# Will this change to a Trainium2 kernel pass its check?

The kernel runs 3 model parts in a row (mamba780, stable3, mt5d) on the 8 cores of one Trainium2 chip. It is written with Tile and Bass and kept as a source tree under src/, which a build step joins into one file. The check builds it, runs it in the instruction-level simulator with the race detector on, and compares the outputs with a reference. The source before the change passes.

## The change

~~~diff
--- a/src/common/exchange.py
+++ b/src/common/exchange.py
@@ -4,20 +4,24 @@
     def __init__(self, k, stack, shapes):
         inbox, outbox = k.arena.frame("inbox"), k.fixed
         self.k = k
-        self.got = {n: inbox.tile("in_" + n, [s[0], CORES, *s[1:]], d) for n, (s, d) in shapes.items()}
-        self.mine = {n: outbox.tile("out_" + n, list(s), d) for n, (s, d) in shapes.items()}
+        self.mine = {n: outbox.tile("out_" + n, list(s), d) for n, (s, d, _) in shapes.items()}
+        self.got = {n: inbox.tile("in_" + n, list(s) if trade else [s[0], CORES, *s[1:]], d) for n, (s, d, trade) in shapes.items()}
         self.cc = stack.enter_context(k.tc.collective(replica_groups=GROUP, shared_outs=[t[:] for t in self.got.values()], sems=len(shapes) + 1))
         *sems, self.local = self.cc.sems
         self.sem = dict(zip(shapes, sems))
         self.sent = 0
-    def gather(self, name):
+    def _send(self, name, **pattern):
         mine, got = self.mine[name], self.got[name]
-        free = " ".join("abcd"[: len(mine.shape) - 1])
-        n = self.cc.remote_dma_broadcast_einops(got[:], mine[:], remote_sem=self.sem[name], local_sem=self.local,
-                                                repeat=f"R p {free} -> S p R {free}")
+        n = self.cc.remote_dma_broadcast_einops(got[:], mine[:], remote_sem=self.sem[name], local_sem=self.local, **pattern)
         self.sent += self.k.nc.gpsimd.remote_dma_broadcast_local_sem_inc
         self.cc.wait_inc(self.sem[name], n, acquire=[got[:]])
         return got
+    def gather(self, name):
+        free = " ".join("abcd"[: len(self.mine[name].shape) - 1])
+        return self._send(name, repeat=f"R p {free} -> S p R {free}")
+    def trade(self, name):
+        free = " ".join("abcd"[: len(self.mine[name].shape) - 2])
+        return self._send(name, rearrange=f"R p S {free} -> S p R {free}")
     def finish(self):
         self.cc.wait_inc(self.local, self.sent, acquire_for_writing=[t[:] for t in self.mine.values()], block_collective=True)
 
--- a/src/common/kern.py
+++ b/src/common/kern.py
@@ -1,9 +1,11 @@
 from src.common.arena import Arena
+from src.common.stream import Stream
 class Kern:
     def __init__(self, tc, ins, outs, stack):
         self.tc, self.nc, self.ins, self.outs = tc, tc.nc, ins, outs
         self.arena = Arena(tc, stack)
         self.pid = tc.nc.partition_id()
+        self.stream = Stream(self)
         self.fixed = self.arena.frame("fixed")
     def bank(self, number, name, shape, dtype):
         return self.arena.bank(number, name, shape, dtype)
--- /dev/null
+++ b/src/common/stream.py
@@ -0,0 +1,14 @@
+from concourse import mybir
+WAIT = mybir.DependencyInfo(mybir.DependencyClass.Sync, mybir.DependencyReason.DATA)
+class Stream:
+    def __init__(self, k):
+        self.k, self.gate = k, None
+    def load(self, dst, src):
+        ins = self.k.nc.sync.dma_start(out=dst, in_=src)
+        if self.gate is not None:
+            self.k.tc.add_manual_dep(ins.ins, self.gate.ins.name, WAIT, reason="the stream pauses for an exchange")
+            self.gate = None
+        return ins
+    def hold(self, ins):
+        self.gate = ins
+
--- a/src/main.py
+++ b/src/main.py
@@ -2,12 +2,13 @@
 from src.common.kern import Kern
 from src.schedule import run
 ALL = ("core_a", "core_b", "hbm")
-BY_COLUMN = ("mamba780_w_z", "mamba780_w_dt", "mamba780_w_o", "stable3_w_q", "stable3_w_k", "stable3_w_v", "mt5d_w_gate", "mt5d_w_up")
+BY_COLUMN = ("mamba780_w_z", "mamba780_w_dt", "stable3_w_q", "stable3_w_k", "stable3_w_v", "mt5d_w_gate", "mt5d_w_up")
 BY_ENTRY = ("mamba780_dt_bias", "mamba780_a_log", "mamba780_skip", "mamba780_g_o")
 BY_HEAD = ("stable3_k_past", "stable3_v_past")
 def input_shard_spec():
     spec = {name: (None, ALL) for name in BY_COLUMN}
     spec |= {name: (ALL,) for name in BY_ENTRY}
+    spec["mamba780_w_o"] = (ALL, None)
     return spec | {name: (None, ALL, None, None) for name in BY_HEAD}
 def tile_stack_mamba780_stable3_mt5d_kernel(tc, ins, outs):
     with ExitStack() as stack:
--- a/src/mamba780/config.py
+++ b/src/mamba780/config.py
@@ -12,5 +12,6 @@
 EPS = 1e-5
 COLS = D // 8
 CUT = 64
+MIX = COLS // 2 + 1
 MSG = COLS // 2 + 4
 
--- a/src/mamba780/conv.py
+++ b/src/mamba780/conv.py
@@ -1,6 +1,6 @@
 from src.common.pe import chain
 from src.common.types import F4, FN, OP, P
-from src.mamba780.config import T, TAPS
+from src.mamba780.config import NCH, T, TAPS
 def silu2(k, out, x, th):
     k.nc.scalar.activation(th, x, FN.Tanh, scale=0.5)
     k.nc.vector.scalar_tensor_tensor(out, th, 1.0, x, OP.add, OP.mult)
@@ -12,4 +12,6 @@
     silu2(k, m.uS[:, part, :], ps[:], m.th[:, part, :])
 def gate(k, m):
     silu2(k, m.zS[:], m.z[:], m.zth[:])
+    for i in range(NCH):
+        k.nc.gpsimd.tensor_scalar(m.zG[:, i, :], m.zS[:, i, :], m.g_o_col[:, i : i + 1], None, OP.mult)
 
--- a/src/mamba780/load.py
+++ b/src/mamba780/load.py
@@ -3,15 +3,15 @@
 from src.common.types import BF, P
 from src.mamba780.config import KT, NCH, NU, OWN, TAPS, WIDE
 def load_x(k, m):
-    k.nc.sync.dma_start(out=m.x[:], in_=k.ins["mamba780_x"][:, :])
+    k.stream.load(m.x[:], k.ins["mamba780_x"][:, :])
 def load_weights(k, m):
-    nc, ins = k.nc, k.ins
-    nc.sync.dma_start(out=m.w_dt[:], in_=ins["mamba780_w_dt"].rearrange("(p j) n -> p j n", j=KT))
+    load, ins = k.stream.load, k.ins
+    load(m.w_dt[:], ins["mamba780_w_dt"].rearrange("(p j) n -> p j n", j=KT))
     wu = ins["mamba780_w_u"].rearrange("(p j) n -> p j n", j=KT)
-    nc.sync.dma_start(out=m.w_u[:, :, OWN:], in_=wu[:, :, WIDE:])
-    nc.sync.dma_start(out=m.w_u[:, :, 0:OWN], in_=wu[:, :, bass.ds(k.pid * OWN, OWN)])
-    nc.sync.dma_start(out=m.w_z[:], in_=ins["mamba780_w_z"].rearrange("(p j) n -> p j n", j=KT))
-    nc.sync.dma_start(out=m.w_o[:], in_=ins["mamba780_w_o"].rearrange("(c p) n -> p c n", p=P))
+    load(m.w_u[:, :, OWN:], wu[:, :, WIDE:])
+    load(m.w_u[:, :, 0:OWN], wu[:, :, bass.ds(k.pid * OWN, OWN)])
+    load(m.w_z[:], ins["mamba780_w_z"].rearrange("(p j) n -> p j n", j=KT))
+    load(m.w_o[:], ins["mamba780_w_o"].rearrange("(c p) n -> p c n", p=P))
 def load_small(k, m):
     act, ins, w = k.nc.scalar, k.ins, m.work
     m.g_a = w.tile("g_a", [P, KT], BF)
@@ -21,7 +21,7 @@
     m.taps = w.tile("taps", [TAPS, NU * P], BF)
     act.dma_start(out=m.taps[:, OWN:], in_=ins["mamba780_taps"][:, WIDE:])
     act.dma_start(out=m.taps[:, 0:OWN], in_=ins["mamba780_taps"][:, bass.ds(k.pid * OWN, OWN)])
-    m.skip = row_to_all(k, w, "skip", ins["mamba780_skip"], BF, queue=act)
+    m.skip = row_to_all(k, w, "skip", ins["mamba780_skip"], BF)
     m.g_o = w.tile("g_o", [NCH, P], BF)
-    act.dma_start(out=m.g_o[:], in_=ins["mamba780_g_o"].rearrange("(c p) -> c p", p=P))
+    k.nc.gpsimd.dma_start(out=m.g_o[:], in_=ins["mamba780_g_o"].rearrange("(c p) -> c p", p=P))
 
--- a/src/mamba780/mix.py
+++ b/src/mamba780/mix.py
@@ -1,6 +1,6 @@
 from src.common.pe import chain, flip
-from src.common.types import BF, F4, FN, OP, P
-from src.mamba780.config import HE, NCH, OWN, OWN_HEADS, T
+from src.common.types import BF, CORES, F4, FN, OP, P
+from src.mamba780.config import COLS, HE, NCH, OWN_HEADS, T
 def link(k, m):
     ps = k.bank(1, "link_ps", [P, T], F4)
     k.nc.tensor.matmul(ps[:], lhsT=m.uS[:, NCH, :], rhs=m.uS[:, NCH + 1, :], start=True, stop=True)
@@ -13,21 +13,24 @@
     m.val = m.work.tile("val", [T, OWN_HEADS, HE], BF)
     k.nc.vector.tensor_tensor(m.val[:], vt[:].rearrange("t c (b e) -> t (c b) e", e=HE), m.dt_half[:].unsqueeze(2).to_broadcast([T, OWN_HEADS, HE]), OP.mult)
 def mix(k, m, msg):
-    nc, w = k.nc, m.work
+    nc = k.nc
     pm = k.bank(2, "mix_ps", [P, NCH, T], F4)
     for i in range(NCH):
         for b in range(2):
             h = 2 * i + b
             nc.tensor.matmul(pm[b * HE : (b + 1) * HE, i, :], lhsT=m.val[:, h, :], rhs=m.faded[:, h, :], start=True, stop=False)
         nc.tensor.matmul(pm[:, i, :], lhsT=m.diag_skip[:, i, :], rhs=m.uS[:, i, :], start=False, stop=True)
-    mix_bf = w.tile("mix_bf", [P, NCH, T], BF)
-    nc.vector.scalar_tensor_tensor(mix_bf[:], pm[:], 0.5, m.zS[:], OP.mult, OP.mult)
-    sq = w.tile("mix_sq", [P, NCH, T], BF)
-    nc.scalar.activation(sq[:], mix_bf[:], FN.Square)
+    nc.vector.scalar_tensor_tensor(m.mixG[:], pm[:], 0.5, m.zG[:], OP.mult, OP.mult)
+    nc.vector.scalar_tensor_tensor(m.mix[:], pm[:], 0.5, m.zS[:], OP.mult, OP.mult)
+    sq = m.work.tile("mix_sq", [P, NCH, T], BF)
+    nc.scalar.activation(sq[:], m.mix[:], FN.Square)
+    for g in range(4):
+        ps = k.bank((0, 1, 5, 7)[g], f"part_ps{g}", [T, 2, COLS], F4)
+        cols = slice(2 * g * COLS, (2 * g + 2) * COLS)
+        chain(nc, ps[:].rearrange("t a n -> t (a n)"), ((m.mixG[:, i, :], m.w_o[:, i, cols]) for i in range(NCH)))
+        out = msg[:, 2 * g : 2 * g + 2, 0 : COLS // 2].bitcast(BF)
+        (nc.scalar.copy if g % 2 else nc.vector.tensor_copy)(out, ps[:])
     ss = k.bank(3, "mix_ss", [T, 1], F4)
     chain(nc, ss[:], ((sq[:, i, :], k.consts.ones[:, 0:1]) for i in range(NCH)))
-    out = msg[:, 0 : OWN // 2].bitcast(BF).rearrange("p (c t) -> p c t", t=T)
-    for i in range(NCH):
-        nc.vector.tensor_scalar(out[:, i, :], mix_bf[:, i, :], m.g_o_col[:, i : i + 1], None, OP.mult)
-    nc.vector.tensor_copy(msg[:, OWN // 2 :], ss[:])
+    nc.vector.tensor_copy(msg[:, :, COLS // 2], ss[:].to_broadcast([T, CORES]))
 
--- a/src/mamba780/out.py
+++ b/src/mamba780/out.py
@@ -2,15 +2,14 @@
 from src.common.norms import rsqrt_mean
 from src.common.pe import chain
 from src.common.types import AX, BF, CORES, F4, FN, OP
-from src.mamba780.config import COLS, CUT, EPS, NCH, OWN, T, WIDE
-def out(k, m, every, msg):
+from src.mamba780.config import COLS, CUT, EPS, T, WIDE
+def out(k, m, got, msg):
     nc, w = k.nc, m.work
     ss = w.tile("mix_total", [T, 1], F4)
-    nc.vector.tensor_reduce(ss[:], every[:, :, OWN // 2 :].rearrange("p r one -> p (r one)"), AX.X, OP.add)
+    first = nc.vector.tensor_reduce(ss[:], got[:, :, COLS // 2], AX.X, OP.add)
     rstd = rsqrt_mean(k, w, "mix", ss[:], WIDE, EPS)
     py = k.bank(2, "y0_ps", [T, COLS], F4)
-    blocks = [(r, i) for r in range(CORES) for i in range(NCH)]
-    chain(nc, py[:], ((every[:, r, i * T // 2 : (i + 1) * T // 2].bitcast(BF), m.w_o[:, b, :]) for b, (r, i) in enumerate(blocks)))
+    chain(nc, py[:], ((k.consts.ident[:], got[:, r, 0 : COLS // 2].bitcast(BF)) for r in range(CORES)))
     y = msg[:, 0 : COLS // 2].bitcast(BF)
     junk = w.tile("y0_junk", [T, COLS], BF)
     for i, (at, n) in enumerate(((0, CUT), (CUT, COLS - CUT))):
@@ -18,4 +17,5 @@
         nc.vector.scalar_tensor_tensor(y[:, part], py[:, part], rstd[:], m.x[:, bass.ds(k.pid * COLS + at, n)], OP.mult, OP.add,
                                        accum_out=msg[:, COLS // 2 + i : COLS // 2 + i + 1])
         nc.scalar.activation(junk[:, part], y[:, part], FN.Square, accum_out=msg[:, COLS // 2 + 2 + i : COLS // 2 + 3 + i])
+    return first
 
--- a/src/mamba780/plan.py
+++ b/src/mamba780/plan.py
@@ -1,5 +1,5 @@
 from src.common.types import BF, F4, P
-from src.mamba780.config import COLS, D, KT, NCH, NU, OWN, OWN_HEADS, T, TAPS, WIDE
+from src.mamba780.config import D, KT, NCH, NU, OWN, OWN_HEADS, T, TAPS
 class Mamba:
     pass
 def plan(k):
@@ -16,10 +16,13 @@
     m.th = f.tile("conv_th", [P, NU, T], F4)
     m.zth = f.tile("gate_th", [P, NCH, T], F4)
     m.x = b.tile("x", [T, D], BF)
-    m.w_o = b.tile("w_o", [P, WIDE // P, COLS], BF)
+    m.w_o = b.tile("w_o", [P, NCH, D], BF)
     m.uS = b.tile("uS", [P, NU, T], BF)
     m.zS = b.tile("zS", [P, NCH, T], F4)
     m.fade = b.tile("fade", [P, OWN_HEADS, T], BF)
+    m.zG = b.tile("zG", [P, NCH, T], F4)
+    m.mix = b.tile("mix_bf", [P, NCH, T], BF)
+    m.mixG = b.tile("mix_g", [P, NCH, T], BF)
     m.faded = b.tile("faded", [P, OWN_HEADS, T], BF)
     m.diag_skip = b.tile("diag_skip", [P, NCH, P], BF)
     return m
--- a/src/mamba780/project.py
+++ b/src/mamba780/project.py
@@ -10,8 +10,9 @@
         chain(k.nc, ps[:, n, :], ((m.w_u[:, j, i * P : (i + 1) * P], m.hT[:, j, :]) for j in range(KT)))
     part = slice(blocks[0], blocks[-1] + 1)
     copy(m.uT[:, part, TAPS - 1 :], ps[:])
-def project_z(k, m):
-    m.z = k.bank(6, "z_ps", [P, NCH, T], F4)
-    for i in range(NCH):
+def project_z(k, m, blocks):
+    if 0 in blocks:
+        m.z = k.bank(6, "z_ps", [P, NCH, T], F4)
+    for i in blocks:
         chain(k.nc, m.z[:, i, :], ((m.w_z[:, j, i * P : (i + 1) * P], m.hT[:, j, :]) for j in range(KT)))
 
--- a/src/mt5d/load.py
+++ b/src/mt5d/load.py
@@ -7,10 +7,9 @@
     for i, name in enumerate(("g_a", "g_c", "g_m")):
         k.nc.gpsimd.dma_start(out=d.gains[i * NK : (i + 1) * NK, :], in_=k.ins["mt5d_" + name].rearrange("(j p) -> j p", p=P))
 def load_weights(k, d, parts):
-    nc, ins = k.nc, k.ins
     heads = bass.ds(d.mine * P, P)
     def rows(tile, name, cols=slice(None)):
-        nc.sync.dma_start(out=tile[:], in_=ins["mt5d_" + name].rearrange("(j p) n -> p j n", p=P)[:, :, cols])
+        k.stream.load(tile[:], k.ins["mt5d_" + name].rearrange("(j p) n -> p j n", p=P)[:, :, cols])
     for tile, name in parts:
         rows(tile, name, heads if tile.shape[2] == P else slice(None))
 def gain_columns(k, d):
--- a/src/schedule.py
+++ b/src/schedule.py
@@ -1,7 +1,7 @@
 from src.common.consts import Consts
 from src.common.exchange import Exchange
 from src.common.tables import LOGS, TANH, switch
-from src.common.types import BF, ENG, F4, P
+from src.common.types import BF, CORES, ENG, F4, P
 from src.mamba780 import config as mc
 from src.mamba780 import conv, decay, mix, norm, out, project, small
 from src.mamba780 import load as m_load
@@ -18,47 +18,47 @@
 from src.stable3 import plan as s_plan
 from src.stable3 import project as s_project
 MESSAGES = {
-    "mix": ((mc.T, mc.OWN // 2 + 1), F4),
-    "y0": ((mc.T, mc.MSG), F4),
-    "heads": ((sc.E, sc.OWN_HEADS, sc.B), BF),
-    "y1a": ((P, sc.B), BF),
-    "y1r": ((sc.B, sc.COLS_R), BF),
-    "self": ((P, dc.B), BF),
-    "cross": ((P, dc.B), BF),
-    "hidden": ((P, dc.NH * dc.B), BF),
-    "y2": ((dc.B, P), BF),
+    "mix": ((mc.T, CORES, mc.MIX), F4, True),
+    "y0": ((mc.T, mc.MSG), F4, False),
+    "heads": ((sc.E, sc.OWN_HEADS, sc.B), BF, False),
+    "y1a": ((P, sc.B), BF, False),
+    "y1r": ((sc.B, sc.COLS_R), BF, False),
+    "self": ((P, dc.B), BF, False),
+    "cross": ((P, dc.B), BF, False),
+    "hidden": ((P, dc.NH * dc.B), BF, False),
+    "y2": ((dc.B, P), BF, False),
 }
 def run(k, stack):
     k.x = x = Exchange(k, stack, MESSAGES)
     stack.enter_context(k.tc.manual_schedule(engines={ENG.PE, ENG.DVE, ENG.Activation, ENG.SP}))
     m, s = m_plan(k), s_plan.plan(k)
+    switch(k, LOGS)
     m_load.load_x(k, m)
     m_load.load_small(k, m)
-    switch(k, LOGS)
     m_load.load_weights(k, m)
-    s_load.load_weights(k, s)
+    s_load.load_weights(k, s, 0)
     k.consts = Consts(k)
     decay.triangles(k, m)
     s_load.load_small(k, s)
+    fold.gains(k, s)
     mamba(k, m, x)
-    s_plan.plan_cache(k, s)
-    s_load.load_keys(k, s)
     fold.bias(k, s, 0)
     fold.fold(k, s, 0)
-    out.out(k, m, x.got["mix"], x.mine["y0"])
+    k.stream.hold(out.out(k, m, x.got["mix"], x.mine["y0"]))
+    s_load.load_weights(k, s, 1)
     y0 = x.gather("y0")
+    s_plan.plan_cache(k, s)
     s_plan.plan_vals(k, s, 5)
-    s_load.load_vals(k, s, 0)
     fold.bias(k, s, 1)
     fold.fold(k, s, 1)
     stable(k, s, x, y0)
     decoder(k, s, x)
     x.finish()
 def mamba(k, m, x):
+    norm.norm(k, m)
+    project.project_dt(k, m)
     small.columns(k, m)
-    norm.norm(k, m)
     small.diagonals(k, m)
-    project.project_dt(k, m)
     decay.steps(k, m)
     k.nc.vector.memset(m.uT[:, :, 0 : mc.TAPS - 1], 0.0)
     project.project_u(k, m, (3, 4), 1, k.nc.scalar.copy)
@@ -66,32 +66,37 @@
     conv.conv(k, m, (3, 4), 3)
     mix.link(k, m)
     project.project_u(k, m, (0, 1, 2), 2, k.nc.vector.tensor_copy)
+    project.project_z(k, m, (0,))
     conv.conv(k, m, (0, 1, 2), 4)
-    project.project_z(k, m)
+    project.project_z(k, m, (1, 2))
+    conv.gate(k, m)
     mix.values(k, m)
-    conv.gate(k, m)
     switch(k, LOGS)
     mix.mix(k, m, x.mine["mix"])
-    x.gather("mix")
+    x.trade("mix")
 def stable(k, s, x, y0):
-    fold.bias(k, s, 2)
-    fold.fold(k, s, 2)
     s_norm.weights(k, s)
     soft.masks(k, s)
     scores.prepare(k, s)
-    keys.turn_keys(k, s, range(0, 12))
-    s_norm.norm(k, s, y0)
+    k.stream.hold(s_norm.norm(k, s, y0))
+    s_load.load_weights(k, s, 2)
+    s_load.load_keys(k, s)
+    s_load.load_vals(k, s, 0)
     s_norm.rows(k, s, y0)
     s_project.project(k, s, 0)
     s_project.rotate(k, s, 0)
     s_project.project(k, s, 1)
     scores.queries(k, s)
-    s_project.project(k, s, 2)
+    fold.bias(k, s, 2)
+    fold.fold(k, s, 2)
     s_project.rotate(k, s, 1)
     s_project.new_scores(k, s)
+    keys.turn_keys(k, s, range(0, scores.PER))
+    s_project.project(k, s, 2)
     s_plan.plan_late(k, s)
     for g in range(scores.BANKS):
-        keys.turn_keys(k, s, range(max(12, g * scores.PER), (g + 1) * scores.PER))
+        if g:
+            keys.turn_keys(k, s, range(g * scores.PER, (g + 1) * scores.PER), (6, 7, 3, 4))
         scores.scores(k, s, g)
     s_plan.plan_vals(k, s, 3)
     s_load.load_vals(k, s, 5)
--- a/src/stable3/fold.py
+++ b/src/stable3/fold.py
@@ -1,5 +1,5 @@
 from src.common.pe import chain
-from src.common.types import F4, OP, P
+from src.common.types import F4, FN, OP, P
 from src.stable3.config import B, NA, NB, OWN
 def blocks(s, i):
     return [s.wA[:, i, j, :] for j in range(NA)] + [s.wB[:, i, j, :] for j in range(NB)]
@@ -8,10 +8,14 @@
     every = blocks(s, i) + [s.wC[:, i, j, :] for j in range(NA)]
     chain(k.nc, ps[:], ((s.bias[:, c : c + 1].to_broadcast([P, B]), w) for c, w in enumerate(every)))
     k.nc.scalar.copy(s.bw[:, i, :], ps[:])
+def gains(k, s):
+    s.gain_f = k.fixed.tile("s_gain_f", [P, NA + NB + NA], F4)
+    k.nc.gpsimd.tensor_copy(s.gain_f[:], s.gain[:])
 def fold(k, s, i):
+    nc, gain = k.nc, s.gain_f
     for c, w in enumerate(blocks(s, i)):
-        k.nc.vector.tensor_scalar(w, w, s.gain[:, c : c + 1], None, OP.mult)
+        nc.scalar.activation(w, w, FN.Copy, scale=gain[:, c : c + 1])
         if c < NA:
             at = NA + NB + c
-            k.nc.vector.scalar_tensor_tensor(w, s.wC[:, i, c, :], s.gain[:, at : at + 1], w, OP.mult, OP.add)
+            nc.vector.scalar_tensor_tensor(w, s.wC[:, i, c, :], gain[:, at : at + 1], w, OP.mult, OP.add)
 
--- a/src/stable3/keys.py
+++ b/src/stable3/keys.py
@@ -4,9 +4,9 @@
 PER = KEY_CHUNK // 2
 def turned(s, i):
     return s.keys[i // PER][:].rearrange("p (a c n) -> p a c n", a=PER, c=BLOCKS)[:, i % PER, :, :]
-def turn_keys(k, s, pairs):
+def turn_keys(k, s, pairs, banks=(6, 7)):
     for i in pairs:
-        ps = k.bank(6 + i % 2, f"kT_ps{i}", [P, BLOCKS, P], BF)
+        ps = k.bank(banks[i % len(banks)], f"kT_ps{i}", [P, BLOCKS, P], BF)
         pair = turned(s, i)
         for c in range(BLOCKS):
             flip(k, ps[:, c, :], pair[:, c, :])
--- a/src/stable3/load.py
+++ b/src/stable3/load.py
@@ -15,25 +15,23 @@
     s.bias, s.gain = cols
     s.cos = row_to_all(k, f, "cos", ins["stable3_cos"][0, :], BF, rows=B)
     s.sin = row_to_all(k, f, "sin", ins["stable3_sin"][0, :], BF, rows=B)
-def load_weights(k, s):
-    nc, ins = k.nc, k.ins
-    for i, name in enumerate("qkv"):
-        w = ins["stable3_w_" + name]
-        nc.sync.dma_start(out=s.wA[:, i, :, :], in_=w[0:START_B, :].rearrange("(p s) n -> p s n", s=NA))
-        nc.sync.dma_start(out=s.wB[:, i, :, :], in_=w[START_B:START_C, :].rearrange("(p s) n -> p s n", s=NB))
-        nc.sync.dma_start(out=s.wC[:, i, :, :], in_=w[START_C:D, :].rearrange("(p s) n -> p s n", s=NA))
+def load_weights(k, s, i):
+    w = k.ins["stable3_w_" + "qkv"[i]]
+    k.stream.load(s.wA[:, i, :, :], w[0:START_B, :].rearrange("(p s) n -> p s n", s=NA))
+    k.stream.load(s.wB[:, i, :, :], w[START_B:START_C, :].rearrange("(p s) n -> p s n", s=NB))
+    k.stream.load(s.wC[:, i, :, :], w[START_C:D, :].rearrange("(p s) n -> p s n", s=NA))
 def load_keys(k, s):
     src = k.ins["stable3_k_past"].rearrange("b h (sh sl) e -> (h sh) b (sl e)", sl=SLO)
     for i, t in enumerate(s.keys):
         b = i * KEY_CHUNK
-        k.nc.sync.dma_start(out=t[:].rearrange("p (b n) -> p b n", b=KEY_CHUNK), in_=src[:, b : b + KEY_CHUNK, :])
+        k.stream.load(t[:].rearrange("p (b n) -> p b n", b=KEY_CHUNK), src[:, b : b + KEY_CHUNK, :])
 def load_vals(k, s, first):
     src = k.ins["stable3_v_past"].rearrange("(g a) h (sh sl) e -> (a h sh) g (sl e)", a=TWO, sl=VLO)
     for i in range(first, len(s.vals)):
         t, g = s.vals[i], i * VAL_CHUNK
-        k.nc.sync.dma_start(out=t[:, 0 : VAL_CHUNK * VLO * E].rearrange("p (g n) -> p g n", g=VAL_CHUNK), in_=src[:, g : g + VAL_CHUNK, :])
+        k.stream.load(t[:, 0 : VAL_CHUNK * VLO * E].rearrange("p (g n) -> p g n", g=VAL_CHUNK), src[:, g : g + VAL_CHUNK, :])
 def load_out(k, s, which):
     w = k.ins["stable3_w_o"].rearrange("(h e) n -> e h n", e=E)
     first, n, at = {"a": (k.pid * COLS_A, COLS_A, 0), "r": (k.pid * COLS_R + START_R, COLS_R, COLS_A)}[which]
-    k.nc.sync.dma_start(out=s.w_o[:, :, at : at + n], in_=w[:, :, bass.ds(first, n)])
+    k.stream.load(s.w_o[:, :, at : at + n], w[:, :, bass.ds(first, n)])
 
--- a/src/stable3/norm.py
+++ b/src/stable3/norm.py
@@ -12,7 +12,7 @@
     nc, w = k.nc, s.work
     sums = y0[:, :, COLS // 2 :].rearrange("t r (c a) -> t r c a", a=2)
     part = w.tile("s_parts", [T, CORES, 2, 2], F4)
-    nc.vector.tensor_tensor(part[:], sums, s.counts[:], OP.mult)
+    first = nc.vector.tensor_tensor(part[:], sums, s.counts[:], OP.mult)
     mean = w.tile("s_mean", [T, 2], F4)
     nc.vector.tensor_reduce(mean[:], part[:].rearrange("t r c a -> t c r a"), AX.XY, OP.add)
     sq = w.tile("s_sq", [T, 1], F4)
@@ -29,6 +29,7 @@
         for i in range(4):
             flip(k, ps[:, i, :], split[4 * g + i])
         (nc.scalar.copy if g == 1 else nc.vector.tensor_copy)(s.xT[:, 4 * g : 4 * g + 4, :], ps[:, :, FIRST:])
+    return first
 def rows(k, s, y0):
     nc = k.nc
     rows = y0[:, :, 0 : COLS // 2].bitcast(BF)
--- a/src/stable3/scores.py
+++ b/src/stable3/scores.py
@@ -32,13 +32,13 @@
             u0, n = todo[mine[0]][1], len(mine)
             nc.tensor.matmul(ps[:, j, u0 * OWN_HEADS : (u0 + n) * OWN_HEADS], lhsT=kT[:, c, :],
                              rhs=s.q[:, mine[0] : mine[0] + n, :, i], start=False, stop=j == PER - 1 and c == BLOCKS - 1)
-    half = PER // 2
-    nc.vector.tensor_copy(s.s_sb[:, g * PER : g * PER + half, :], ps[:, 0:half, :])
-    nc.scalar.copy(s.s_sb[:, g * PER + half : (g + 1) * PER, :], ps[:, half:, :])
+    (nc.scalar.copy if g == 1 else nc.vector.tensor_copy)(s.s_sb[:, g * PER : (g + 1) * PER, :], ps[:])
 def by_sequence(k, s):
-    s.t = k.bank(2, "t_ps", [B, OWN_HEADS, SLO, SHI], F4)
+    s.t = []
     cols = s.s_sb[:].rearrange("p a (x l h) -> p (a x) l h", l=SLO, h=OWN_HEADS)
     for h in range(OWN_HEADS):
+        ps = k.bank((2, 3, 4, 6)[h], f"t_ps{h}", [B, SLO, P], F4)
         for sl in range(SLO):
-            k.nc.tensor.matmul(s.t[:, h, sl, :], lhsT=cols[:, :, sl, h], rhs=k.consts.ident_f[:, h * SHI : (h + 1) * SHI], start=True, stop=True)
+            k.nc.tensor.transpose(ps[:, sl, :], cols[:, :, sl, h], k.consts.ident_f[:])
+        s.t.append(ps[:, :, h * SHI : (h + 1) * SHI])
 
--- a/src/stable3/soft.py
+++ b/src/stable3/soft.py
@@ -5,27 +5,21 @@
 def soft(k, s):
     nc, w = k.nc, s.late
     col = [B, OWN_HEADS]
-    top = w.tile("s_top", col, F4)
-    nc.vector.tensor_reduce(top[:], s.t[:].rearrange("b h l x -> b h (l x)"), AX.X, OP.max)
-    nc.vector.tensor_tensor(top[:], top[:], s.s_new[:], OP.max)
-    low = w.tile("s_low", col, F4)
-    nc.vector.tensor_scalar(low[:], top[:], -SCALE, None, OP.mult)
-    gap = w.tile("s_gap", col, F4)
+    top, low, gap, total, fresh, inv = (w.tile("s_" + n, col, F4) for n in ("top", "low", "gap", "sum", "fresh", "inv"))
+    prob = w.tile("s_prob", [B, OWN_HEADS, SLO, SHI], F4)
+    for h in range(OWN_HEADS):
+        one = slice(h, h + 1)
+        nc.vector.tensor_reduce(top[:, one], s.t[h], AX.XY, OP.max)
+        nc.vector.tensor_tensor(top[:, one], top[:, one], s.s_new[:, one], OP.max)
+        nc.vector.tensor_scalar(low[:, one], top[:, one], -SCALE, None, OP.mult)
+        nc.scalar.activation(prob[:, h, :, :], s.t[h], FN.Exp, bias=low[:, one], scale=SCALE, accum_out=total[:, one])
     nc.vector.tensor_tensor(gap[:], s.s_new[:], top[:], OP.subtract)
-    prob = w.tile("s_prob", [B, OWN_HEADS, SLO * SHI], F4)
-    total = w.tile("s_sum", col, F4)
-    for h in range(OWN_HEADS):
-        nc.scalar.activation(prob[:, h, :], s.t[:, h, :, :].rearrange("b l x -> b (l x)"), FN.Exp, bias=low[:, h : h + 1], scale=SCALE, accum_out=total[:, h : h + 1])
-    fresh = w.tile("s_fresh", col, F4)
     nc.scalar.activation(fresh[:], gap[:], FN.Exp, scale=SCALE)
     nc.vector.tensor_tensor(total[:], total[:], fresh[:], OP.add)
-    inv = w.tile("s_inv", col, F4)
     nc.vector.reciprocal(inv[:], total[:])
-    s.fresh = w.tile("s_fresh_normed", col, F4)
-    nc.vector.tensor_tensor(s.fresh[:], fresh[:], inv[:], OP.mult)
     normed = w.tile("s_normed", [B, VLO, OWN_HEADS, VHI], BF)
     for h in range(OWN_HEADS):
-        src = prob[:, h, :].rearrange("b (l v two) -> b two l v", l=SLO, two=2)
+        src = prob[:, h, :, :].rearrange("b l (v two) -> b two l v", two=2)
         dst = normed[:, :, h, :].rearrange("b (two l) v -> b two l v", two=2)
         if h % 2:
             nc.scalar.activation(dst, src, FN.Copy, scale=inv[:, h : h + 1])
@@ -35,13 +29,12 @@
     for a in range(TWO):
         for sl in range(VLO):
             flip(k, ps[a * 64 : a * 64 + 64, sl, :, :].rearrange("p g a -> p (g a)"), normed[:, sl, :, :].rearrange("b h x -> b (h x)"))
+    s.fresh = w.tile("s_fresh_normed", col, F4)
+    nc.vector.tensor_tensor(s.fresh[:], fresh[:], inv[:], OP.mult)
+    pT = w.tile("pT", [P, TWO, VLO, G], BF)
+    nc.vector.tensor_copy(pT[:].rearrange("p a l g -> p l g a"), ps[:])
     for n in range(TWO * OWN_HEADS):
-        a = n // OWN_HEADS
-        mask = s.p_mask[:, n : n + 1]
-        if n % 2:
-            nc.scalar.activation(s.p[:, n, :, :], ps[:, :, :, a], FN.Copy, scale=mask)
-        else:
-            nc.vector.tensor_scalar(s.p[:, n, :, :], ps[:, :, :, a], mask, None, OP.mult)
+        nc.vector.tensor_scalar(s.p[:, n, :, :], pT[:, n // OWN_HEADS, :, :], s.p_mask[:, n : n + 1], None, OP.mult)
 def masks(k, s):
     s.p_mask = k.fixed.tile("p_mask", [P, TWO * OWN_HEADS], F4)
     t = s.p_mask[:]
~~~

## Review

Nothing has been run yet. The change moves w_o to rows, adds a trade exchange, a Stream with a manual dependency and new tiles. kern.py imports from src/common/arena.py. How does it place tiles and banks?

~~~text
$ grep -rnE .+ src/common/arena.py
1:from math import prod
2:from src.common.types import SIZE
3:KB = 1024
4:BANK = 2 * KB
5:SIZES = {"keys": 60 * KB, "vals": 60 * KB + 128, "proj": 37 * KB + 512, "inbox": 28 * KB, "fixed": 22 * KB}
6:LIMIT = 212_800
7:REGIONS = {name: sum(list(SIZES.values())[:i]) for i, name in enumerate(SIZES)}
8:assert sum(SIZES.values()) <= LIMIT
9:class Frame:
10:    def __init__(self, arena, region, skip=0):
11:        self.arena, self.region = arena, region
12:        self.base, self.size = REGIONS[region], SIZES[region]
13:        self.top = skip
14:    def tile(self, name, shape, dtype):
15:        at = self.top
16:        self.top += -(-prod(shape[1:]) * SIZE[dtype] // 32) * 32
17:        assert self.top <= self.size, f"region {self.region}: {name} ends at {self.top} of {self.size}"
18:        return self.arena.sbuf.tile(shape, dtype, name=name, offset=self.base + at)
19:class Arena:
20:    def __init__(self, tc, stack):
21:        self.sbuf = stack.enter_context(tc.sbuf_pool(name="arena", bufs=1))
22:        self.psum = stack.enter_context(tc.psum_pool(name="banks", bufs=1))
23:    def frame(self, region, skip=0):
24:        return Frame(self, region, skip)
25:    def bank(self, number, name, shape, dtype):
26:        return self.psum.tile(shape, dtype, name=name, offset=number * BANK)
~~~

Frame.tile fixes offsets by region with sizes in arena.py line 5 and a size assertion at line 17; bank maps a number to a 2 KB offset. What does the schedule order, in the attention tail and the decoder?

~~~text
$ cat -n src/schedule.py | sed -n '76,137p'
76	def stable(k, s, x, y0):
77	    fold.bias(k, s, 2)
78	    fold.fold(k, s, 2)
79	    s_norm.weights(k, s)
80	    soft.masks(k, s)
81	    scores.prepare(k, s)
82	    keys.turn_keys(k, s, range(0, 12))
83	    s_norm.norm(k, s, y0)
84	    s_norm.rows(k, s, y0)
85	    s_project.project(k, s, 0)
86	    s_project.rotate(k, s, 0)
87	    s_project.project(k, s, 1)
88	    scores.queries(k, s)
89	    s_project.project(k, s, 2)
90	    s_project.rotate(k, s, 1)
91	    s_project.new_scores(k, s)
92	    s_plan.plan_late(k, s)
93	    for g in range(scores.BANKS):
94	        keys.turn_keys(k, s, range(max(12, g * scores.PER), (g + 1) * scores.PER))
95	        scores.scores(k, s, g)
96	    s_plan.plan_vals(k, s, 3)
97	    s_load.load_vals(k, s, 5)
98	    s_load.load_out(k, s, "a")
99	    scores.by_sequence(k, s)
100	    soft.soft(k, s)
101	    values.new_values(k, s)
102	    values.pads(k, s)
103	    values.values(k, s, x.mine["heads"][:])
104	def decoder(k, s, x):
105	    d = d_plan.plan(k)
106	    d_load.load_small(k, d)
107	    d_load.load_weights(k, d, ((d.w_q, "w_q"), (d.w_k, "w_k"), (d.w_v, "w_v"), (d.mem, "mem"), (d.w_ck, "w_ck"), (d.w_cv, "w_cv")))
108	    d_load.load_weights(k, d, ((d.w_o, "w_o"), (d.w_cq, "w_cq"), (d.w_co, "w_co")))
109	    s_load.load_out(k, s, "r")
110	    d_load.load_weights(k, d, ((d.w_gate, "w_gate"), (d.w_up, "w_up"), (d.w_down, "w_down")))
111	    heads = x.gather("heads")
112	    d_plan.plan_work(k, d)
113	    attend.mask(k, d)
114	    d_load.gain_columns(k, d)
115	    s_out.out_a(k, s, heads, x.mine["y1a"])
116	    y1 = x.gather("y1a")
117	    d_load.fold(k, d, 0, (d.w_q, d.w_k, d.w_v))
118	    x0 = y1[:, 0 : dc.NK, :]
119	    attend.self_attend(k, d, x0, x.mine["self"])
120	    mixed = x.gather("self")
121	    memory.turn(k, d)
122	    memory.keys(k, d)
123	    d_load.fold(k, d, 1, (d.w_cq,))
124	    x1, x1b = attend.project_back(k, d, "a", mixed, d.w_o, x0)
125	    memory.values(k, d)
126	    attend.cross_attend(k, d, x1, x1b, x.mine["cross"])
127	    mixed = x.gather("cross")
128	    d_load.fold(k, d, 2, (d.w_gate, d.w_up))
129	    x2, x2b = attend.project_back(k, d, "c", mixed, d.w_co, x1)
130	    ffn.hidden(k, d, x2, x2b, x.mine["hidden"], lambda: switch(k, TANH))
131	    every = x.gather("hidden")
132	    s_out.out_r(k, s, heads, x.mine["y1r"])
133	    s_out.rows_a(k, d.work, y1)
134	    ffn.down(k, d, every, x.mine["y2"])
135	    y2 = x.gather("y2")
136	    s_out.rows_r(k, x.gather("y1r"))
137	    ffn.store(k, y2)
~~~

The tail keeps by_sequence, soft, values and the decoder in the old order. The new tiles need room, and the weights and caches of stable3 lie in the same arena. Which regions and skips do plan, plan_cache, plan_vals and plan_late take?

~~~text
$ cat -n src/stable3/plan.py | sed -n '1,35p'
1	from src.common.types import BF, F4, P
2	from src.mamba780.config import T
3	from src.stable3.config import B, COLS_A, COLS_R, D, E, G, HEADS, KEY_CHUNK, NA, NB, OWN, OWN_HEADS, PAD, PAIRS, SLO, TWO, UNITS, VAL_CHUNK, VLO
4	EARLY = 44_416
5	class Stable:
6	    pass
7	def plan(k):
8	    s = Stable()
9	    proj, early = k.arena.frame("proj"), k.arena.frame("vals", skip=EARLY)
10	    s.work = early
11	    s.wA = proj.tile("wA", [P, 3, NA, OWN], BF)
12	    s.wB = proj.tile("wB", [P, 3, NB, OWN], BF)
13	    s.wC = proj.tile("wC", [P, 3, NA, OWN], BF)
14	    s.bw = k.fixed.tile("s_bw", [B, 3, OWN], F4)
15	    s.x = k.fixed.tile("s_x", [T, D], BF)
16	    s.xn = early.tile("s_xn", [T, D - 1024], BF)
17	    s.xT = early.tile("s_xT", [P, NA + NB, B], BF)
18	    s.qkv = k.fixed.tile("s_qkv", [B, 3, OWN_HEADS, E], F4)
19	    s.q_pad = early.tile("q_pad", [B, OWN_HEADS, PAD + E + PAD], BF)
20	    s.zero = early.tile("zero_q", [P, 512], BF)
21	    return s
22	def plan_cache(k, s):
23	    keys, s.val_frame = k.arena.frame("keys"), k.arena.frame("vals")
24	    s.keys = [keys.tile(f"keys{i}", [P, KEY_CHUNK * SLO * E], BF) for i in range(B // KEY_CHUNK)]
25	    s.vals = []
26	def plan_vals(k, s, n):
27	    for i in range(len(s.vals), len(s.vals) + n):
28	        pad = 64 if i == G // VAL_CHUNK - 1 else 0
29	        s.vals.append(s.val_frame.tile(f"vals{i}", [P, VAL_CHUNK * VLO * E + pad], BF))
30	def plan_late(k, s):
31	    late = k.arena.frame("proj")
32	    s.late = late
33	    s.s_sb = late.tile("s_sb", [P, PAIRS, UNITS * OWN_HEADS], F4)
34	    s.p = late.tile("p_diag", [P, TWO * OWN_HEADS, VLO, G], BF)
35	    s.w_o = k.arena.frame("proj", skip=17920).tile("s_w_o", [E, HEADS, COLS_A + COLS_R], BF)
~~~

The early tiles of stable3 start at EARLY 44416 in vals. plan_late puts s_w_o at skip 17920 of proj, so the question is whether s_sb, p_diag and the soft tiles with the new pT end in front of it. Which sizes does src/stable3/config.py give for that sum?

~~~text
$ cat -n src/stable3/config.py | sed -n '1,20p'
1	B = 96
2	FIRST = 32
3	D = 2560
4	HEADS, OWN_HEADS, E = 32, 4, 80
5	OWN = OWN_HEADS * E
6	PAST = 128
7	SCALE = 0.111803399
8	EPS = 1e-6
9	TURN = 10
10	NA, NB = 8, 4
11	START_B, START_C = 1024, 1536
12	SHI, SLO = 32, 4
13	PAIRS = B // 2
14	BLOCKS = 5
15	UNITS = 2 * SLO
16	PAD = 128
17	VHI, VLO, TWO = 16, 8, 2
18	G = B // TWO
19	COLS_A, COLS_R, START_R = 128, 192, 1024
20	KEY_CHUNK, VAL_CHUNK = 12, 6
~~~

With B 96, OWN_HEADS 4, PAIRS 48, UNITS 8, G 48: s_sb 6144 plus p_diag 6144, seven column tiles of 32, prob 2048, normed 1024 and pT 1536 give 17120, under 17920. v_new also lies on s.late. Which size, writer and readers does v_new have, and what else does values.py allocate?

~~~text
$ cat -n src/stable3/values.py | sed -n '1,24p'
1	from src.common.types import BF, F4, OP, P
2	from src.stable3.config import B, E, G, OWN_HEADS, TWO, VAL_CHUNK, VLO
3	def new_values(k, s):
4	    s.v_new = s.late.tile("v_new", [B, OWN_HEADS, P], BF)
5	    k.nc.gpsimd.memset(s.v_new[:], 0.0)
6	    k.nc.vector.tensor_tensor(s.v_new[:, :, 0:E], s.qkv[:, 2, :, :], s.fresh[:].unsqueeze(2).to_broadcast([B, OWN_HEADS, E]), OP.mult)
7	def pads(k, s):
8	    k.nc.gpsimd.memset(s.vals[-1][:, VAL_CHUNK * VLO * E :], 0.0)
9	def window(s, g, sl):
10	    at = ((g % VAL_CHUNK) * VLO + sl) * E
11	    t = s.vals[g // VAL_CHUNK]
12	    return t[:, at : at + P] if at + P <= t.shape[1] else t[:, at : at + E]
13	def values(k, s, mixT):
14	    nc = k.nc
15	    ps = k.bank(4, "mix_ps_s", [P, G, TWO, OWN_HEADS], F4)
16	    even_odd = k.consts.ident[0:B, 0:B].rearrange("b (g a) -> b g a", a=TWO)
17	    for h in range(OWN_HEADS):
18	        for a in range(TWO):
19	            nc.tensor.matmul(ps[:, :, a, h], lhsT=s.v_new[:, h, :], rhs=even_odd[:, :, a], start=h == 0 and a == 0, stop=False)
20	    for g in range(G):
21	        for sl in range(VLO):
22	            w = window(s, g, sl)
23	            nc.tensor.matmul(ps[0 : w.shape[1], g, :, :], lhsT=w, rhs=s.p[:, :, sl, g], start=False, stop=g == G - 1 and sl == VLO - 1)
24	    nc.vector.tensor_copy(mixT.rearrange("e h (g a) -> e h g a", a=TWO), ps[0:E, :, :, :].rearrange("e g a h -> e h g a"))
~~~

v_new is 1024 bytes on s.late, written by gpsimd and DVE in new_values and read by values. Together 17120 plus 1024 ends at 18144, past 17920, so v_new shares 224 bytes with s_w_o. How do out_a and out_r read s_w_o, and do they allocate on the late frame?

~~~text
$ cat -n src/stable3/out.py | sed -n '1,28p'
1	from concourse import bass
2	from src.common.pe import chain, flip
3	from src.common.types import BF, CORES, F4, P
4	from src.stable3.config import B, COLS_A, COLS_R, FIRST, OWN_HEADS, START_R
5	def heads(every):
6	    return [every[:, r, h, :] for r in range(CORES) for h in range(OWN_HEADS)]
7	def out_a(k, s, every, msg):
8	    nc = k.nc
9	    ps = k.bank(1, "y1_a_ps", [COLS_A, B], F4)
10	    nc.tensor.matmul(ps[:], lhsT=s.x[:, bass.ds(k.pid * COLS_A, COLS_A)], rhs=k.consts.ident[:, FIRST:], start=True, stop=False)
11	    chain(nc, ps[:], ((s.w_o[:, i, 0:COLS_A], x) for i, x in enumerate(heads(every))), first=False)
12	    nc.vector.tensor_copy(msg[:], ps[:])
13	def out_r(k, s, every, msg):
14	    nc = k.nc
15	    ps = k.bank(2, "y1_r_ps", [B, COLS_R], F4)
16	    nc.tensor.matmul(ps[:], lhsT=k.consts.ident[:, FIRST:], rhs=s.x[:, bass.ds(k.pid * COLS_R + START_R, COLS_R)], start=True, stop=False)
17	    chain(nc, ps[:], ((x, s.w_o[:, i, COLS_A:]) for i, x in enumerate(heads(every))), first=False)
18	    nc.scalar.copy(msg[:], ps[:])
19	def rows_r(k, got):
20	    k.nc.gpsimd.dma_start(out=k.outs[1][:, START_R:].rearrange("b (r n) -> b r n", n=COLS_R), in_=got[:])
21	def rows_a(k, frame, got):
22	    y = frame.tile("y1_rows", [B, START_R], BF)
23	    for g in range(0, CORES, 4):
24	        ps = k.bank(7, f"y1_rows_ps{g}", [B, 4, P], BF)
25	        for i in range(4):
26	            flip(k, ps[:, i, :], got[:, g + i, :])
27	        k.nc.scalar.copy(y[:, g * P : (g + 4) * P].rearrange("t (a b) -> t a b", b=P), ps[:])
28	    k.nc.gpsimd.dma_start(out=k.outs[1][:, 0:START_R], in_=y[:])
~~~

out_a and out_r read s_w_o later. What do the docs say of tiles placed by offset?

~~~text
$ grep -rnE 'offset=|overlap' docs
(library or docs, not printed)
~~~

The docs grep pointed to docs/trainium-docs/programming-models/02-tile.md lines 29 and 48 to 71: placed tiles may overlap, and the first write to one waits for the last use of tiles written earlier on its bytes. What does that section state for a later overlapping tile?

~~~text
$ cat -n docs/trainium-docs/programming-models/02-tile.md | sed -n '44,76p'
(library or docs, not printed)
~~~

02-tile.md line 48 says a tile's first write waits for the last use of tiles written earlier on its bytes; v_new over s_w_o falls under this wait. Which lines of src place a PSUM bank, so that the part_ps banks 0, 1, 5, 7 and the key banks 3, 4 can be compared with tiles still to be read?

~~~text
$ grep -rnE 'bank\(' src
src/stable3/soft.py:34:    ps = k.bank(3, "p_ps", [P, VLO, G, TWO], BF)
src/stable3/norm.py:28:        ps = k.bank((0, 5, 0)[g], f"s_xT_ps{g}", [P, 4, T], BF)
src/stable3/values.py:15:    ps = k.bank(4, "mix_ps_s", [P, G, TWO, OWN_HEADS], F4)
src/stable3/project.py:6:    ps = k.bank(1 + i % 2, f"qkv_ps{i}", [B, OWN], F4)
src/stable3/fold.py:7:    ps = k.bank(3 + i % 2, f"s_bw_ps{i}", [B, OWN], F4)
src/stable3/scores.py:18:        ps = k.bank(3 + i % 2, f"q_ps{i}", [P, OWN_HEADS, PAIRS, 2], BF)
src/stable3/scores.py:25:    ps = k.bank((5, 0, 1)[g], f"s_ps{g}", [P, PER, UNITS * OWN_HEADS], F4)
src/stable3/scores.py:39:    s.t = k.bank(2, "t_ps", [B, OWN_HEADS, SLO, SHI], F4)
src/stable3/out.py:9:    ps = k.bank(1, "y1_a_ps", [COLS_A, B], F4)
src/stable3/out.py:15:    ps = k.bank(2, "y1_r_ps", [B, COLS_R], F4)
src/stable3/out.py:24:        ps = k.bank(7, f"y1_rows_ps{g}", [B, 4, P], BF)
src/stable3/keys.py:9:        ps = k.bank(6 + i % 2, f"kT_ps{i}", [P, BLOCKS, P], BF)
src/mamba780/mix.py:5:    ps = k.bank(1, "link_ps", [P, T], F4)
src/mamba780/mix.py:10:    vt = k.bank(0, "val_ps", [T, NCH, P], BF)
src/mamba780/mix.py:17:    pm = k.bank(2, "mix_ps", [P, NCH, T], F4)
src/mamba780/mix.py:27:    ss = k.bank(3, "mix_ss", [T, 1], F4)
src/mamba780/norm.py:19:        ps = k.bank((0, 6, 7)[g], f"hT_ps{g}", [P, 4, T], BF)
src/mamba780/decay.py:44:        ps = k.bank((5, 7)[g], f"fade_ps{g}", [P, 3, T], F4)
src/mamba780/project.py:5:    m.dt_ps = k.bank(0, "dt_ps", [T, OWN_HEADS], F4)
src/mamba780/project.py:8:    ps = k.bank(bank, f"u_ps{bank}", [P, len(blocks), T], F4)
src/mamba780/project.py:14:    m.z = k.bank(6, "z_ps", [P, NCH, T], F4)
src/mamba780/small.py:6:    ps = k.bank(5, "cols_ps", [P, NU * TAPS + NCH + 1], BF)
src/mamba780/conv.py:8:    ps = k.bank(bank, f"conv_ps{bank}", [P, len(blocks), T], F4)
src/mamba780/out.py:11:    py = k.bank(2, "y0_ps", [T, COLS], F4)
src/common/kern.py:8:    def bank(self, number, name, shape, dtype):
src/common/kern.py:9:        return self.arena.bank(number, name, shape, dtype)
src/common/arena.py:25:    def bank(self, number, name, shape, dtype):
src/mt5d/norm.py:9:    ps = k.bank(0, name + "_row_ps", [P, B], F4)
src/mt5d/norm.py:13:    ps = k.bank(0, name + "_col_ps", [B, 1], F4)
src/mt5d/memory.py:6:        ps = k.bank(5 + j % 2, f"memT_ps{j}", [P, NM, P], BF)
src/mt5d/memory.py:12:        ps = k.bank(5 + i, f"d_kT_ps{i}", [P, n], F4)
src/mt5d/memory.py:17:        ps = k.bank(5 + c % 2, f"d_v_ps{c}", [P, P], F4)
src/mt5d/ffn.py:18:    ps = k.bank(1, "f_ps", [P, 2, NH, B], F4)
src/mt5d/ffn.py:32:    yps = k.bank(2, "f_y_ps", [B, P], F4)
src/mt5d/attend.py:8:    ps = k.bank(bank, name + "_ps", [P, B], F4)
src/mt5d/attend.py:18:        ps = k.bank(3 + g, f"{name}_back{g}", [P, 3, B], F4)
src/mt5d/attend.py:31:    qps, kps, vps = k.bank(1, "a_q_ps", [P, B], F4), k.bank(2, "a_k_ps", [P, B], F4), k.bank(3, "a_v_ps", [B, P], F4)
src/mt5d/attend.py:43:        ps = k.bank(1 + h, f"a_s_ps{h}", [B, B], F4)
src/mt5d/attend.py:48:    pps = k.bank(3, "a_p_ps", [B, OWN_HEADS, B], BF)
src/mt5d/attend.py:53:    mps = k.bank(4, "a_mix_ps", [P, B], F4)
(45 lines in all)
~~~

The bank grep puts p_ps on bank 3 and mix_ps_s on bank 4. Does v_new over s_w_o stop the build?

## Verdict

1. The change adds pT to soft.py on s.late, a frame of proj, the region in which plan.py line 35 places s_w_o at skip 17920.
2. Before: s_sb 6144, p_diag 6144, seven columns of 32 (224), prob 2048, normed 1024 and v_new 1024 (values.py line 4) end at 16608, below 17920.
3. Now pT adds 2*8*48*2 = 1536. pT ends at 17120, and v_new covers 17120 to 18144, so 224 bytes lie on s_w_o. The assertion in arena.py line 17 checks the region end, not this overlap.
4. load_out "a" (schedule line 98) writes s_w_o before the gpsimd memset of v_new. 02-tile.md line 48 makes that first write wait for the last use of s_w_o. out_a and out_r (out.py lines 11 and 17) read s_w_o with the gathered heads. That message comes from values(), whose matmuls read v_new. The waits form a cycle, which weighs most.
5. Banks: soft reads t_ps on 3 and 4 in front of p_ps and mix_ps_s; no conflict is seen there.
6. Open: the encoding of the rearrange pattern, add_manual_dep, the complete sum of m.work against EARLY 44416, and precision. The gates on out.out and s_norm.norm stand ahead of loads that those steps likely do not need.

Forecast: deadlock.

## The check

~~~text
tile_stack_mamba780_stable3_mt5d.py: 41 modules, 1140 lines
E   concourse.bass_interp.DeadlockException: Deadlock detected!
E   Tile a_mask_1981 (needed by I-1982, InstMemset from src/mt5d/attend.py:27) is waiting for a slot of tag 'offset=61440 bytes=384 bufs=1 align_bytes=32' of pool 'arena' (bufs=1); live tiles on the bytes of that tag's free slots: vals0_583.
E   Tile v_new_1549 (needed by I-1550, InstMemset from src/stable3/values.py:5) is waiting for a slot of tag 'offset=140128 bytes=1024 bufs=1 align_bytes=32' of pool 'arena' (bufs=1); live tiles on the bytes of that tag's free slots: s_w_o_987.
E   If tiles on the same bytes must be live at the same time, give one of them other bytes, for example with offset= or a larger ring window.
Core 0 deadlocked waiting for tile slot a_mask_1981 (space=SB, bytes=49152, tag=Some("offset=61440 bytes=384 bufs=1 align_bytes=32_arena_95")) in I-1982
Core 0 deadlocked waiting for tile slot v_new_1549 (space=SB, bytes=131072, tag=Some("offset=140128 bytes=1024 bufs=1 align_bytes=32_arena_95")) in I-1550
(cores stuck: [0]; every core's waits and its program are in check.log)
1 failed
~~~

## Finding the cause

The check answered with a deadlock: v_new at offset 140128 waits for s_w_o. That offset is the proj base 123008 plus 17120. Moving pT onto the bytes of s_sb at the start of proj would cure it if s_sb is dead by then. Which lines of src use s_sb, s.p or pT, or a frame on proj?

~~~text
$ grep -rnE 's_sb|pT\b|s\.p\[|"proj"|s\.late|memT' src
src/stable3/soft.py:6:    nc, w = k.nc, s.late
src/stable3/soft.py:34:    pT = w.tile("pT", [P, TWO, VLO, G], BF)
src/stable3/soft.py:35:    nc.vector.tensor_copy(pT[:].rearrange("p a l g -> p l g a"), ps[:])
src/stable3/soft.py:37:        nc.vector.tensor_scalar(s.p[:, n, :, :], pT[:, n // OWN_HEADS, :, :], s.p_mask[:, n : n + 1], None, OP.mult)
src/stable3/values.py:4:    s.v_new = s.late.tile("v_new", [B, OWN_HEADS, P], BF)
src/stable3/values.py:23:            nc.tensor.matmul(ps[0 : w.shape[1], g, :, :], lhsT=w, rhs=s.p[:, :, sl, g], start=False, stop=g == G - 1 and sl == VLO - 1)
src/stable3/plan.py:9:    proj, early = k.arena.frame("proj"), k.arena.frame("vals", skip=EARLY)
src/stable3/plan.py:31:    late = k.arena.frame("proj")
src/stable3/plan.py:32:    s.late = late
src/stable3/plan.py:33:    s.s_sb = late.tile("s_sb", [P, PAIRS, UNITS * OWN_HEADS], F4)
src/stable3/plan.py:35:    s.w_o = k.arena.frame("proj", skip=17920).tile("s_w_o", [E, HEADS, COLS_A + COLS_R], BF)
src/stable3/scores.py:35:    (nc.scalar.copy if g == 1 else nc.vector.tensor_copy)(s.s_sb[:, g * PER : (g + 1) * PER, :], ps[:])
src/stable3/scores.py:38:    cols = s.s_sb[:].rearrange("p a (x l h) -> p (a x) l h", l=SLO, h=OWN_HEADS)
src/common/arena.py:5:SIZES = {"keys": 60 * KB, "vals": 60 * KB + 128, "proj": 37 * KB + 512, "inbox": 28 * KB, "fixed": 22 * KB}
src/mt5d/plan.py:19:    d.memT = k.arena.frame("proj").tile("d_memT", [P, NK, MEM], BF)
src/mt5d/memory.py:6:        ps = k.bank(5 + j % 2, f"memT_ps{j}", [P, NM, P], BF)
src/mt5d/memory.py:9:        (k.nc.vector.tensor_copy if j % 2 else k.nc.scalar.copy)(d.memT[:, j, :], ps[:].rearrange("p c n -> p (c n)"))
src/mt5d/memory.py:13:        chain(k.nc, ps[:], ((d.w_ck[:, j, :], d.memT[:, j, at : at + n]) for j in range(NK)))
src/mt5d/memory.py:18:        chain(k.nc, ps[:], ((d.memT[:, j, c * P : (c + 1) * P], d.w_cv[:, j, :]) for j in range(NK)))
src/mt5d/attend.py:51:    pT = w.tile("a_pT", [B, OWN_HEADS, B], BF)
src/mt5d/attend.py:52:    nc.vector.tensor_copy(pT[:], pps[:])
src/mt5d/attend.py:56:        nc.tensor.matmul(mps[part, :], lhsT=v[:, part], rhs=pT[:, h, :], start=True, stop=True)
src/mt5d/attend.py:76:        pT = w.tile(f"c_pT{h}", [P, NM, B], BF)
src/mt5d/attend.py:79:        nc.vector.tensor_copy(pT[:], pps[:])
src/mt5d/attend.py:81:        chain(nc, mps[part, :], ((d.v[:, c, part], pT[:, c, :]) for c in range(NM)))
~~~

The grep shows s_sb written at scores.py 35 and read through cols at line 38, which by_sequence consumes before soft; pT is written at soft.py 35 and read at 37, and d_memT follows later in memory.py. Does placing pT at the start of proj, on the bytes of s_sb, let the check finish?

The message names v_new, 1024 bytes at offset 140128, waiting for the live tile s_w_o. proj starts at 61440 + 61568 = 123008, so v_new sits 17120 into proj and s_w_o starts at 17920 (plan.py line 35). The change added pT (soft.py line 34), 1536 bytes on s.late, which moved v_new from 15584 to 17120 and its end from 16608 to 18144. load_out "a" writes s_w_o before new_values runs its memset, so that memset (values.py line 5) waits for the last use of s_w_o, in out_a and out_r. These read the gathered heads, which values() produces from v_new. The cycle never opens, and the wait of a_mask for vals0 is likely a consequence, since values() reads vals0 behind v_new.

~~~diff
--- a/src/stable3/soft.py
+++ b/src/stable3/soft.py
@@ -31,7 +31,7 @@
             flip(k, ps[a * 64 : a * 64 + 64, sl, :, :].rearrange("p g a -> p (g a)"), normed[:, sl, :, :].rearrange("b h x -> b (h x)"))
     s.fresh = w.tile("s_fresh_normed", col, F4)
     nc.vector.tensor_tensor(s.fresh[:], fresh[:], inv[:], OP.mult)
-    pT = w.tile("pT", [P, TWO, VLO, G], BF)
+    pT = k.arena.frame("proj").tile("pT", [P, TWO, VLO, G], BF)
     nc.vector.tensor_copy(pT[:].rearrange("p a l g -> p l g a"), ps[:])
     for n in range(TWO * OWN_HEADS):
         nc.vector.tensor_scalar(s.p[:, n, :, :], pT[:, n // OWN_HEADS, :, :], s.p_mask[:, n : n + 1], None, OP.mult)
~~~

pT takes the first 1536 bytes of proj, which s_sb (6144 bytes) gives up after the transposes of by_sequence, and v_new returns to 15584 to 16608, clear of s_w_o at 17920. The tile deadlock should go away and the check likely passes; the trade pattern and the precision of bf16 partial sums remain unproven.

~~~text
tile_stack_mamba780_stable3_mt5d.py: 41 modules, 1140 lines
Relative error of output 0 in the simulator: 4.136e-03
Relative error of output 1 in the simulator: 5.132e-03
Relative error of output 2 in the simulator: 7.882e-03
1 passed
~~~

## Why

The change allocated pT, 1536 bytes, on s.late in src/stable3/soft.py. That moved v_new from 15584 to 17120 within proj, so it ended at 18144, over s_w_o, which src/stable3/plan.py places at 17920. load_out "a" writes s_w_o before the memset of v_new, and out_a and out_r still have to read s_w_o with the heads that values() computes from v_new. The build stopped with v_new waiting for the slot of s_w_o. With pT alone moved to the start of proj, over s_sb, the check passed, which bears this out; the wait of a_mask for vals0 was not isolated.

In these runs, v_new ending at 16608, below s_w_o, passed before the change and after the patch, while v_new ending at 18144, over the still needed s_w_o, deadlocked.

Read before the verdict: src/schedule.py:76-137, src/stable3/plan.py:1-35, src/stable3/config.py:1-20, src/stable3/values.py:1-24, src/stable3/out.py:1-28, docs/trainium-docs/programming-models/02-tile.md:44-76.
